# Will this change to a Trainium2 kernel pass its check?

The kernel runs 3 model parts in a row (swinl, fnetl, tinyllama) on the 8 cores of one Trainium2 chip. It is written with Tile and Bass and kept as a source tree under src/, which a build step joins into one file. The check builds it, runs it in the instruction-level simulator with the race detector on, and compares the outputs with a reference. The source before the change passes.

## The change

~~~diff
--- a/src/common/consts.py
+++ b/src/common/consts.py
@@ -6,6 +6,8 @@
     ("eighth", "x2", 16128, [128, 128], BF16),
     ("flip", "const", 768, [128, 32], BF16),
     ("ones", "const", 832, [1, 128], BF16),
+    ("pr_src", "const", 7520, [128, 2], F32),
+    ("pr_dst", "out", 9216, [128, 16], F32),
     ("neg_half", "const", 1088, [128, 2], F32),
     ("tiny", "const", 1120, [128, 8], F32),
     ("mean8", "const", 6656, [128, 128], F32),
@@ -20,6 +22,7 @@
     g, t, pool = k.nc.gpsimd, k.t, k.pool
     k.at["tiny"] = pool.mark(g.memset(t["tiny"][:], 0.0))
     g.memset(t["neg_half"][:], -0.5)
+    k.at["pr_src"] = pool.mark(g.memset(t["pr_src"][:], 0.0))
     k.at["ones"] = pool.mark(g.memset(t["ones"][:], 1.0))
     pool.then(g.memset(t["ident"][:], 0.0))
     k.at["ident"] = pool.mark(diagonal(k, t["ident"][:], -1, 0))
--- a/src/common/exchange.py
+++ b/src/common/exchange.py
@@ -10,4 +10,8 @@
         k.at[name] = got, i.ins.remote_sem_inc()
         k.at[name + "_sent"] = sent, k.nc.gpsimd.remote_dma_broadcast_local_sem_inc
         k.sent.append(k.at[name + "_sent"])
+    def probe(self, i, *marks):
+        k = self.k
+        self.send(f"probe{i}", k.t["pr_dst"][:, 2 * i : 2 * i + 2], k.t["pr_src"][:16, :], k.at["pr_src"], *marks, repeat="R b f -> S (R b) f")
+        k.pool.wait(k.at[f"probe{i}_sent"])
 
--- a/src/common/stream.py
+++ b/src/common/stream.py
@@ -32,6 +32,7 @@
             k.sp.wait((self.ring[i], 16 * turn))
         k.nc.sync.dma_start(out=dst, in_=src).then_inc(self.ring[i], 16)
         self.begun.append((self.ring[i], 16 * (turn + 1)))
+        self.last = (self.ring[i], 16 * (turn + 1))
         if name:
             k.at[name], self.begun = self.begun, []
         return name
--- a/src/schedule.py
+++ b/src/schedule.py
@@ -62,6 +62,7 @@
     nc.gpsimd.remote_dma_hostgen_rebase()
     ln_in.transposed(k)
     consts.windows(k)
+    k.exchange.probe(0, k.at["w_v"])
     k.rank_pool = nc.gpsimd.partition_id()
 def second_loads(k):
     swinl_loads.block(k, k.rank_pool, k.at["s2"])
@@ -72,7 +73,9 @@
     k.exchange.send("x_got", k.t["x_got"][:], k.t["x_own"][:], k.at["x_own"], rearrange="R (S b) f -> S (R b) f")
     nc.scalar.preload_act_table(ACT.Gelu_apprx_tanh)
     fnetl_loads.channels(k, "sin_d", k.pool_side, k.rank_pool)
+    k.exchange.probe(1, k.at["sin_t"])
     k.stream.pieces(3, k.at["mix_got2_sent"], k.at["x_got_sent"])
+    w3 = k.stream.last
     consts.one_hot(k, 7)
     tables.spread(k, 2)
     consts.mean8(k, 3)
@@ -92,6 +95,7 @@
     ln_mid.transposed(k)
     ln_mid.send(k, "h2c")
     ln_mid.to_channels(k)
+    k.exchange.probe(2, w3)
     tables.transpose(k, (4, 5, 6))
     warm(k, 10, 7, hot(k, "w_v"))
     ln_mid.send(k, "h2de", k.at["h2cg"])
@@ -99,7 +103,9 @@
     k.pe.wait(k.at["w_up1"])
     warm(k, 8, 7, hot(k))
     mlp.up(k, "c", (4, 5, 6))
+    w2 = k.stream.last
     mlp.down_channels(k, (0, 1, 7))
+    k.exchange.probe(3, w2)
     fourier.begin(k)
     mlp.up(k, "d", (4, 5, 6))
     warm(k, 2, 0, hot(k))
@@ -123,9 +129,12 @@
     tokens.add(k, "yf", 2, 3, 6)
     tokens.first(k, 2, 3, 6, tokens.nothing, tokens.nothing, lambda: mlp.down(k, "d", 0, 0, 3, k.act))
     k.stream.pieces(3, k.at["yf2"])
+    w3 = k.stream.last
     tokens.send_transposed(k, "xT2", "x1hi", "xT2", 2, 3, 7, k.dve)
+    k.exchange.probe(4, w3)
     tokens.low_part(k, 2)
     k.stream.pieces(6, k.at["xT2_sent"])
+    w6 = k.stream.last
     tokens.begin_first(k, 0, 2, 2)
     gate_up.fold(k, 0)
     mlp.up(k, "e", (4, 5, 0))
@@ -134,6 +143,7 @@
     fnetl_mlp.down(k, 2, 2, 4, both)
     fnetl_mlp.send(k, 2)
     tokens.send_transposed(k, "xT01", "x1hi", "xT01", 0, 2, 7, k.dve)
+    k.exchange.probe(5, w6)
     mlp.down(k, "d", 0, 1, 3, k.act)
     for j, (batch, i) in enumerate((("d", 1), ("d", 2), ("e", 0), ("e", 1))):
         for n in range(2):
@@ -161,7 +171,9 @@
             fnetl_mlp.down_half(k, a, 0, n, (6, 2)[a] + n)
         fnetl_mlp.send(k, a, k.at["z"])
     mlp.finish(k, 6, k.at["y0c0"], k.at["y0c1"])
+    k.exchange.probe(6, k.at["w_up7"])
     mlp.send_rows(k)
+    k.exchange.probe(7, k.at["w_dn3_5"])
     gate_up.fold(k, 5, 6, 7)
     gate_up.matmuls(k, range(4))
     inputs.rows(k, 3)
~~~

## Review

The diff adds eight probe sends that go through exchange.send in src/common/exchange.py with a repeat argument and a list of marks. How does send wait on its marks and allot its semaphores?

~~~text
$ cat -n src/common/exchange.py | sed -n '1,20p'
1	class Exchange:
2	    def __init__(self, k):
3	        self.k, self.n = k, 0
4	    def send(self, name, dst, src, *after, **form):
5	        k, tc = self.k, self.k.tc
6	        got, sent = tc.alloc_semaphore(f"got_{self.n}", fresh=True), tc.alloc_semaphore(f"sent_{self.n}")
7	        self.n += 1
8	        k.pool.wait(*after)
9	        i = k.nc.gpsimd.remote_dma_broadcast_einops(dst, src, remote_sem=got, local_sem=sent, **form)
10	        k.at[name] = got, i.ins.remote_sem_inc()
11	        k.at[name + "_sent"] = sent, k.nc.gpsimd.remote_dma_broadcast_local_sem_inc
12	        k.sent.append(k.at[name + "_sent"])
~~~

Lines 6 to 12 show that send waits on its marks on pool, takes one fresh and one ordinary semaphore by number n, files both counts in k.at and appends the sent count to k.sent. Ordering of the tiles is not shown. The names k.sent, alloc_semaphore and pool.wait come from those lines: where are k.sent, the semaphores and the wait method set or used across src?

~~~text
$ grep -rnE '\.sent\b|alloc_semaphore|Exchange|exchange\.send|def (wait|mark|then)|clear|_sem' src
src/swinl/mix.py:13:    k.exchange.send(f"mix_got{m}", t["mix_got"][:, m], t["mix"][:, m], k.at[f"mix{m}"], rearrange="R (S b) i c -> S (R b) i c")
src/swinl/ln_mid.py:58:    k.exchange.send(name + "g", dst, src, *marks, *after, repeat="R p c -> S p R c")
src/swinl/ln_mid.py:67:    k.exchange.send("x1o", t["x1o"][:], t["x1c"][80:128, :], k.at["x1c0"], k.at["x1c1"], rearrange="R (a b) (S c) -> S (R b) a c", sizes={"a": 3, "S": 8})
src/swinl/mlp.py:59:            k.exchange.send(f"redc{j // 2}", dst, src, done[-2:], rearrange="R (S b) f -> S (R b) f")
src/swinl/mlp.py:61:    k.exchange.send("red5", k.t["red5"][:], k.t["part5"][:], *(k.at[f"part5_{g}"] for g in range(5)), *after, rearrange="R (S b) g c -> S (R b) g c")
src/schedule.py:72:    k.exchange.send("x_got", k.t["x_got"][:], k.t["x_own"][:], k.at["x_own"], rearrange="R (S b) f -> S (R b) f")
src/common/stream.py:7:        self.ring = [k.tc.alloc_semaphore(f"load_{i}") for i in range(RING + HEAD)]
src/common/stream.py:42:        sem = self.k.tc.alloc_semaphore(f"{self.name}_{self.n}")
src/common/lanes.py:3:        self.e, self.sem, self.n, self.seen = engine, tc.alloc_semaphore(f"{name}_lane"), 0, {}
src/common/lanes.py:4:    def mark(self, inst):
src/common/lanes.py:8:    def wait(self, *marks):
src/common/lanes.py:17:    def then(self, inst):
src/common/exchange.py:1:class Exchange:
src/common/exchange.py:6:        got, sent = tc.alloc_semaphore(f"got_{self.n}", fresh=True), tc.alloc_semaphore(f"sent_{self.n}")
src/common/exchange.py:9:        i = k.nc.gpsimd.remote_dma_broadcast_einops(dst, src, remote_sem=got, local_sem=sent, **form)
src/common/exchange.py:10:        k.at[name] = got, i.ins.remote_sem_inc()
src/common/exchange.py:11:        k.at[name + "_sent"] = sent, k.nc.gpsimd.remote_dma_broadcast_local_sem_inc
src/common/exchange.py:12:        k.sent.append(k.at[name + "_sent"])
src/common/gather.py:8:    got, sent = k.tc.alloc_semaphore(f"{name}_got", fresh=True), k.tc.alloc_semaphore(f"{name}_sent")
src/common/gather.py:20:                g.remote_dma(dst, src, remote_sem=got, local_sem=sent, pid=pid, routing_id=rid, dma_engine_mask=mask)
src/common/gather.py:25:    k.sent.append((sent, 16 * n))
src/common/kernel.py:2:from src.common.exchange import Exchange
src/common/kernel.py:12:        self.t, self.dram, self.at, self.sent = {}, {}, {}, []
src/common/kernel.py:14:        self.stream, self.exchange = Stream(self), Exchange(self)
src/common/kernel.py:29:        for sem, n in self.sent:
src/tinyllama/down.py:25:    k.exchange.send(f"red3_{n}", t["red3"][:, c], t["part3"][32:, c], done, rearrange="R (S b) f -> S (R b) f")
src/tinyllama/down.py:36:    k.exchange.send("y2g", k.dram["y2g"][:, :].rearrange("t (n c) -> t n c", n=8), t["y2"][:], done, repeat="R (n b) f -> S (R b) n f", sizes={"n": 8})
src/tinyllama/inputs.py:45:    k.exchange.send("rms", t["rms"][:], own[:16, :], m, repeat="R b f -> S (R b) f")
src/fnetl/tokens.py:93:    k.exchange.send(name, to.rearrange("p r a c -> p r (a c)") if hi - lo > 1 else to, own, done, repeat="R p f -> S p R f")
src/fnetl/tokens.py:96:    k.exchange.send(f"y1g{a}", dst, k.t["y1o"][:, a, :], k.at[f"y1o{a}"], repeat="R (h b) c -> S (R b) h c", sizes={"h": 8})
src/fnetl/mlp.py:49:    k.exchange.send(f"red2_{a}", t["red2"][:, a, :], t["part2"][:, a, :], k.at[f"part2_{a}"], *after, rearrange="R (S b) f -> S (R b) f")
src/fnetl/fourier.py:35:    k.exchange.send("xrow", k.t["xrow"][:], k.t["xs"][:], k.at["xs"], rearrange="R (S b) a c -> S b a R c")
src/fnetl/fourier.py:65:    k.exchange.send(f"yf{a}", t["red2"][:, a, :], t["part2"][:, a, :], k.at[f"yf_part{a}"], *after, rearrange="R (S b) f -> S (R b) f")
~~~

The grep gives kernel.py line 29 as the place where src reads k.sent, lanes.py line 8 as wait, and the shape of the probe transfer also at inputs.py line 45. What does the end of the kernel wait for, in src/common/kernel.py?

~~~text
$ cat -n src/common/kernel.py | sed -n '1,60p'
1	from src.common.arena import Arena
2	from src.common.exchange import Exchange
3	from src.common.lanes import Lane
4	from src.common.stream import Side, Stream
5	class Kernel:
6	    def __init__(self, tc, ins):
7	        self.tc, self.nc, self.ins = tc, tc.nc, ins
8	        nc = tc.nc
9	        self.pe, self.act, self.dve = Lane(tc, nc.tensor, "pe"), Lane(tc, nc.scalar, "act"), Lane(tc, nc.vector, "dve")
10	        self.pool, self.sp = Lane(tc, nc.gpsimd, "pool"), Lane(tc, nc.sync, "sp")
11	        self.arena = Arena(nc)
12	        self.t, self.dram, self.at, self.sent = {}, {}, {}, []
13	        self.bank_free = {b: () for b in range(8)}
14	        self.stream, self.exchange = Stream(self), Exchange(self)
15	        self.act_side, self.pool_side, self.sp_side = Side(self, self.act, "aside"), Side(self, self.pool, "pside"), Side(self, self.sp, "sside")
16	    def put(self, plan):
17	        for name, zone, offset, shape, dtype in plan:
18	            self.t[name] = self.arena.put(name, zone, offset, shape, dtype)
19	    def put_dram(self, plan):
20	        for name, shape, dtype, shared in plan:
21	            self.dram[name] = self.nc.dram_tensor(name, list(shape), dtype, **(dict(addr_space="Shared") if shared else {}))
22	    def take(self, *banks):
23	        for b in banks:
24	            self.pe.wait(*self.bank_free[b])
25	    def give(self, marks, *banks):
26	        for b in banks:
27	            self.bank_free[b] = tuple(marks)
28	    def close(self, done, early):
29	        for sem, n in self.sent:
30	            self.pool.wait((sem, n))
31	        self.pool.mark(self.nc.gpsimd.memset(self.t["tiny"][:, 2:3], 0.0))
32	        early = dict(early)
33	        for name in list(early):
34	            for other in self.arena.aliases(name) if name in self.t else ():
35	                early.setdefault(other, early[name])
36	        rest = [self.arena.psum[:]] + [t[:] for n, t in self.t.items() if n not in early]
37	        for lane in (self.pe, self.act, self.dve, self.pool):
38	            done[lane.sem, lane.n] = list(rest)
39	        for name, marks in early.items():
40	            for sem, n in marks:
41	                done.setdefault((sem, n), []).append(self.t[name][:] if name in self.t else self.dram[name][:, :])
~~~

The earlier grep placed Lane.wait at src/common/lanes.py line 8 and a seen table at line 3, and the probe waits through it. How does wait filter marks, and does mark count the instructions that fill pr_src?

~~~text
$ cat -n src/common/lanes.py | sed -n '1,30p'
1	class Lane:
2	    def __init__(self, tc, engine, name):
3	        self.e, self.sem, self.n, self.seen = engine, tc.alloc_semaphore(f"{name}_lane"), 0, {}
4	    def mark(self, inst):
5	        inst.then_inc(self.sem, 1)
6	        self.n += 1
7	        return self.sem, self.n
8	    def wait(self, *marks):
9	        for m in marks:
10	            if isinstance(m, list):
11	                self.wait(*m)
12	                continue
13	            sem, n = m
14	            if self.seen.get(sem.num, 0) < n:
15	                self.e.wait_ge(sem, n)
16	                self.seen[sem.num] = n
17	    def then(self, inst):
18	        m = self.mark(inst)
19	        self.wait(m)
20	        return m
21	def copy(k, lane, dst, src):
22	    return lane.mark(k.nc.scalar.copy(dst, src) if lane is k.act else k.nc.vector.tensor_copy(dst, src))
~~~

Lanes lines 4 to 16 show that wait skips a mark when seen for that semaphore number is already as high, and mark counts one instruction. kernel.py lines 29 to 41 wait for the sent side, then release tiles on four lanes; no wait on probe arrivals stands there. How does lib define alloc_semaphore, fresh and the release of semaphores?

~~~text
$ grep -rnE 'def alloc_semaphore|fresh|free_semaphore|release_sem|clear_sem|def .*sem.*clear|remote_sem_inc|broadcast_local_sem_inc' lib/concourse
(library or docs, not printed)
~~~

The grep pointed to lib/concourse/tile_rust.pyi lines 734 to 751: a fresh semaphore takes an id outside a poison set, and a method counts the fresh ids left. The hits do not give the whole contract. What happens at close to a semaphore whose arrivals are not awaited?

~~~text
$ cat -n lib/concourse/tile_rust.pyi | sed -n '690,755p'
(library or docs, not printed)
~~~

Lines 734 to 747 say that such a semaphore is cleared and freed at the close of the context, unless free_semaphores has done so before that within a critical section; whether unawaited probe arrivals are ordered before that clear is open. The diff puts pr_src at const 7520 and pr_dst at out 9216. Which tiles of src are placed in the zones const and out?

~~~text
$ grep -rnE '"(const|out)", ?[0-9a-z]|"out"|"const"' src
src/swinl/plan.py:11:    ("colb", "const", 1152, [128, 48], BF16),
src/swinl/plan.py:12:    ("rows", "const", 1248, [6, 128], BF16),
src/swinl/plan.py:13:    ("cols", "const", 1504, [128, 60], F32),
src/swinl/plan.py:14:    ("b_o", "const", 1760, [1, 768], BF16),
src/swinl/plan.py:15:    ("b_dn1", "const", 3296, [1, 768], BF16),
src/swinl/plan.py:16:    ("st1", "const", 4832, [128, 2, 12], F32),
src/swinl/plan.py:17:    ("mv1", "const", 4928, [128, 2, 4], F32),
src/swinl/plan.py:18:    ("mx", "const", 4960, [128, 6, 4], F32),
src/swinl/plan.py:19:    ("rs", "const", 5056, [128, 3, 8], F32),
src/swinl/plan.py:20:    ("st2", "const", 5152, [128, 12], F32),
src/swinl/plan.py:21:    ("mv2", "const", 5216, [128, 4], F32),
src/common/arena.py:3:    "const": 7680,
src/common/arena.py:10:    "out": 13312,
src/common/consts.py:3:    ("ident", "const", 0, [128, 128], BF16),
src/common/consts.py:4:    ("wsel", "const", 256, [128, 256], BF16),
src/common/consts.py:7:    ("flip", "const", 768, [128, 32], BF16),
src/common/consts.py:8:    ("ones", "const", 832, [1, 128], BF16),
src/common/consts.py:9:    ("neg_half", "const", 1088, [128, 2], F32),
src/common/consts.py:10:    ("tiny", "const", 1120, [128, 8], F32),
src/common/consts.py:11:    ("mean8", "const", 6656, [128, 128], F32),
src/common/consts.py:12:    ("dev8", "const", 5600, [128, 128], F32),
src/tinyllama/plan.py:6:    ("g_rows", "const", 7168, [16, 128], BF16),
src/tinyllama/plan.py:7:    ("g_col", "const", 7424, [128, 16], F32),
src/tinyllama/plan.py:8:    ("ms", "const", 7488, [128, 8], F32),
src/fnetl/plan.py:11:    ("b_up2b", "const", 5280, [128, 4], BF16),
src/fnetl/plan.py:12:    ("b_up2", "const", 5312, [128, 4], F32),
src/fnetl/plan.py:30:    ("z_rows", "out", 7168, [128, 1024], BF16),
~~~

The list shows ms at const 7488 with 8 F32 columns, ending at 7520, the first byte of pr_src, and z_rows at out 7168 with 1024 BF16 columns, ending at 9216, the first byte of pr_dst. Do zones overlap in src/common/arena.py, and can tiles of another zone lie there?

~~~text
$ cat -n src/common/arena.py | sed -n '1,60p'
1	from src.common.types import F32
2	ZONES = {
3	    "const": 7680,
4	    "w_in": 24576,
5	    "w_o": 9216,
6	    "w_mlp1": 9216,
7	    "w_dft": 32768,
8	    "w_mlp2": 16384,
9	    "w_l3": 69632,
10	    "out": 13312,
11	    "x2": 27488,
12	}
13	class Arena:
14	    def __init__(self, nc):
15	        self.nc, at, self.base = nc, 0, {}
16	        total = sum(ZONES.values())
17	        self.slab = nc.alloc_sbuf_tensor("arena_slab", [128, total // 4], F32)
18	        start = nc.sbuf_base - total
19	        for zone, size in ZONES.items():
20	            self.base[zone] = start + at
21	            at += size
22	        self.psum = nc.alloc_psum_tensor("arena_psum", [128, 8 * 512], F32)
23	        self.span = {}
24	    def put(self, name, zone, offset, shape, dtype):
25	        size = 4 if dtype == F32 else 2
26	        for n in shape[1:]:
27	            size *= n
28	        assert offset % 32 == 0 and offset + size <= ZONES[zone], (name, offset, size)
29	        t = self.nc.alloc_sbuf_tensor_at(name, list(shape), dtype, offset=self.base[zone] + offset)
30	        self.span[name] = self.base[zone] + offset, self.base[zone] + offset + size
31	        return t
32	    def aliases(self, name):
33	        lo, hi = self.span[name]
34	        return [n for n, (a, b) in self.span.items() if n != name and a < hi and lo < b]
35	    def bank(self, b, n=1, dtype=F32):
36	        ap = self.psum[:, b * 512 : (b + n) * 512]
37	        return ap if dtype == F32 else ap.bitcast(dtype)
~~~

Arena lines 18 to 30 give each zone its own range and assert offset alignment and end; with the printed list pr_src and pr_dst start where ms and z_rows end, and no other listed tile reaches either. The diff takes w3, w2 and w6 from stream.last in src/schedule.py. What stands on pool and stream ahead of probes 4 to 7 and after the last probe?

~~~text
$ cat -n src/schedule.py | sed -n '115,194p'
115	    fourier.channels(k, 2, 0, both)
116	    fourier.send(k, 2)
117	    fourier.positions(k, 0, 2, 2, k.dve)
118	    warm(k, 5, 7, hot(k))
119	    tokens.begin_first(k, 2, 3, 6)
120	    for a in range(2):
121	        fourier.channels(k, a, (4, 0)[a], both)
122	        fourier.send(k, a)
123	    tokens.add(k, "yf", 2, 3, 6)
124	    tokens.first(k, 2, 3, 6, tokens.nothing, tokens.nothing, lambda: mlp.down(k, "d", 0, 0, 3, k.act))
125	    k.stream.pieces(3, k.at["yf2"])
126	    tokens.send_transposed(k, "xT2", "x1hi", "xT2", 2, 3, 7, k.dve)
127	    tokens.low_part(k, 2)
128	    k.stream.pieces(6, k.at["xT2_sent"])
129	    tokens.begin_first(k, 0, 2, 2)
130	    gate_up.fold(k, 0)
131	    mlp.up(k, "e", (4, 5, 0))
132	    tokens.add(k, "yf", 0, 2, 2)
133	    tokens.first(k, 0, 2, 2, lambda: fnetl_mlp.up(k, "xT2", (4, 5, 0, 1)), tokens.nothing, tokens.nothing)
134	    fnetl_mlp.down(k, 2, 2, 4, both)
135	    fnetl_mlp.send(k, 2)
136	    tokens.send_transposed(k, "xT01", "x1hi", "xT01", 0, 2, 7, k.dve)
137	    mlp.down(k, "d", 0, 1, 3, k.act)
138	    for j, (batch, i) in enumerate((("d", 1), ("d", 2), ("e", 0), ("e", 1))):
139	        for n in range(2):
140	            mlp.down(k, batch, i, n, (0, 1, 4, 5)[(2 * j + n) % 4], (k.act, k.dve)[n])
141	    for a in range(2):
142	        tokens.low_part(k, a)
143	    tokens.begin_second(k, 2, 3, 6)
144	    mlp.send_parts(k, k.at["red2_2"])
145	    tokens.add(k, "red2_", 2, 3, 6)
146	    tokens.second_statistics(k, 2, 3, 6, tokens.nothing, lambda: mlp.critical_rows(k, 0, 0), lambda: mlp.critical_rows(k, 1, 1))
147	    tokens.second(k, 2, 3, 6)
148	    warm(k, 2, 7, hot(k))
149	    tokens.send_transposed(k, "z", "y1o", "xT2", 2, 3, 7, k.dve)
150	    k.stream.pieces(1, k.at["red5_sent"])
151	    k.stream.until("w_dn3_5", k.at["z_sent"])
152	    inputs.squares(k)
153	    inputs.scale(k, 6)
154	    gate_up.fold(k, 1, 2)
155	    fnetl_mlp.up(k, "xT01", (2, 3, 0, 1))
156	def tinyllama(k):
157	    inputs.sort(k)
158	    gate_up.fold(k, 3, 4)
159	    for a in range(2):
160	        for n in range(2):
161	            fnetl_mlp.down_half(k, a, 0, n, (6, 2)[a] + n)
162	        fnetl_mlp.send(k, a, k.at["z"])
163	    mlp.finish(k, 6, k.at["y0c0"], k.at["y0c1"])
164	    mlp.send_rows(k)
165	    gate_up.fold(k, 5, 6, 7)
166	    gate_up.matmuls(k, range(4))
167	    inputs.rows(k, 3)
168	    gate_up.matmuls(k, (4, 5))
169	    gate_up.matmuls(k, (6, 7), (0,))
170	    gate_up.silu(k, 0)
171	    gate_up.matmuls(k, (6, 7), (1,))
172	    gate_up.silu(k, 1)
173	    down.residual(k, (0, 1))
174	    tokens.begin_second(k, 0, 2, 3)
175	    gate_up.transpose(k, 0, 2)
176	    down.residual(k, (2, 3))
177	    down.matmuls(k, range(3))
178	    gate_up.transpose(k, 1, 4)
179	    tokens.add(k, "red2_", 0, 2, 3)
180	    tokens.second_statistics(k, 0, 2, 3, lambda: down.matmuls(k, (3,)), lambda: down.matmuls(k, (4,)), lambda: down.matmuls(k, (5,)))
181	    tokens.second(k, 0, 2, 3)
182	    for a in range(2):
183	        tokens.send_rows(k, a)
184	    k.rank = k.nc.sync.partition_id()
185	    down.sums(k)
~~~

The diff's new self.last line stands in src/common/stream.py. Which waits stand ahead of a queued piece on sync, and can different increments meet a mark held in self.last?

~~~text
$ cat -n src/common/stream.py | sed -n '1,60p'
1	RING = 4
2	HEAD = 10
3	PIECE = 4096
4	class Stream:
5	    def __init__(self, k):
6	        self.k, self.n, self.queue, self.begun = k, 0, [], []
7	        self.ring = [k.tc.alloc_semaphore(f"load_{i}") for i in range(RING + HEAD)]
8	    def add(self, loads):
9	        for name, dst, src in loads:
10	            rows = dst.shape[1] if len(dst.shape) == 3 else 1
11	            step = rows
12	            while step > 1 and 2 * step * dst.shape[-1] > PIECE:
13	                step = -(-step // 2)
14	            for lo in range(0, rows, step):
15	                hi = min(lo + step, rows)
16	                part = (dst, src) if rows == 1 else (dst[:, lo:hi, :], src[:, lo:hi, :])
17	                self.queue.append((name if hi == rows else None, *part))
18	    def until(self, last, *after):
19	        self.k.sp.wait(*after)
20	        while self.issue() != last:
21	            pass
22	    def pieces(self, n, *after):
23	        self.k.sp.wait(*after)
24	        for _ in range(n):
25	            self.issue()
26	    def issue(self):
27	        k = self.k
28	        name, dst, src = self.queue.pop(0)
29	        i, turn = (RING + self.n, 0) if self.n < HEAD else ((self.n - HEAD) % RING, (self.n - HEAD) // RING)
30	        self.n += 1
31	        if turn:
32	            k.sp.wait((self.ring[i], 16 * turn))
33	        k.nc.sync.dma_start(out=dst, in_=src).then_inc(self.ring[i], 16)
34	        self.begun.append((self.ring[i], 16 * (turn + 1)))
35	        if name:
36	            k.at[name], self.begun = self.begun, []
37	        return name
38	class Side:
39	    def __init__(self, k, lane, name):
40	        self.k, self.lane, self.name, self.n = k, lane, name, 0
41	    def load(self, parts, *after):
42	        sem = self.k.tc.alloc_semaphore(f"{self.name}_{self.n}")
43	        self.n += 1
44	        self.lane.wait(*after)
45	        for dst, src in parts:
46	            self.lane.e.dma_start(out=dst, in_=src).then_inc(sem, 16)
47	        return sem, 16 * len(parts)
~~~

Stream lines 26 to 37 put a wait for the previous turn ahead of each load that reuses a ring semaphore (turn above 0), so a last mark meets one load; schedule lines 116 to 151 trace each stream wait after the send it names. Schedule shows row sends after probe 7. What does a broadcast's local semaphore prove about arrival at the peers?

~~~text
$ grep -rnE 'local_sem|remote_sem|remote_dma_broadcast|hostgen|in flight at|outlive' docs
(library or docs, not printed)
~~~

The docs hits include docs/trainium-docs/programming-models/02-tile.md lines 87 and 319 and the DMA page. What a local count proves about arrival was not shown. Does lib/concourse/bass.py say what the local and remote counts of a broadcast order, how its semaphores must be awaited, and how full its ring may get?

~~~text
$ grep -rnE 'local_sem.*(sent|read|land|arriv|complet|wait|after|once)|(land|arriv|deliver|complet).*(remote_sem|local_sem|semaphore)|must (wait|be waited)|ring.*(capacity|full|overflow|descriptors)|unawaited|remote_sem.*(wait|clear|end)' lib/concourse/bass.py
(library or docs, not printed)
~~~

The grep of lib/concourse/bass.py showed nothing on what a broadcast's local count proves, on its ring's limit or on awaiting arrivals, so those questions stay open. Placement and stream marks come out sound on the lines read. The probes' arrival counts carry no wait in the diff. Does the check accept the close of semaphores whose arrivals this core has not awaited?

## Verdict

1. The diff adds eight small broadcasts, pr_src to pr_dst. Pool waits for a load mark before each and for its sent count after it.
2. Memory: ms ends at 7488 + 32 = 7520, where pr_src starts; z_rows ends at 7168 + 2048 = 9216, where pr_dst starts. Arena lines 18 to 30 separate the zones. No sharing was found.
3. Load marks: stream lines 31 and 32 wait for the previous turn before reusing a ring semaphore, so a last mark names one load. Schedule lines 116 to 151 trace the awaited sends before their stream waits; a cycle is unlikely. Where w_up7 and sin_t are set was not read.
4. Semaphores: exchange lines 6 to 11 take a got and a sent semaphore per probe. Kernel lines 29 and 30 wait for sent counts; the diff adds no wait on a probe's got count. The library stub says that the close of the context clears and frees such a semaphore, unless free_semaphores has done so before that within a critical section.
5. Pr_dst stands in the rest list of kernel line 36, released on four lane marks, none of which names an arrival.
6. Against this, a peer waits for its sent count before later sends that this core may await. That orders arrival only if the local count proves delivery, which no printed line shows. This hazard remains open and weighs most: the peers' increments of got are likely unordered with its clear, a semaphore race.

Forecast: semaphore race.

## The check

~~~text
tile_stack_swinl_fnetl_tinyllama.py: 37 modules, 1571 lines
E   concourse.bass_interp.WorkerRaceCondition: Worker process crashed during simulation: 1 (exit code 1), 2 (exit code 1), 3 (exit code 1), 4 (exit code 1), 5 (exit code 1), 6 (exit code 1), 7 (exit code 1), 8 (exit code 1)
E   Worker 1 raised bass_rust.SemaphoreRace: Pool (I-3936) clears semaphore 126:got_0 from 16 to 0 but is not ordered after these increments of it, which may then land after it:
E     core 0 (I-397) (incremented it to 2)
E     core 4 (I-397) (incremented it to 4)
E     core 7 (I-397) (incremented it to 6)
E     core 3 (I-397) (incremented it to 8)
E     core 1 (I-397) (incremented it to 10)
E     core 2 (I-397) (incremented it to 12)
E     core 6 (I-397) (incremented it to 14)
E     core 5 (I-397) (incremented it to 16)
E   (The other workers' errors are in this exception's `raised`, and on stderr.)
1 failed
~~~

## Finding the cause

The check answers the question: it refuses the close, since Pool clears got_0 unordered after eight increments of 2 each. Exchange lines 6 to 12 and kernel.py lines 29 and 30 show that close waits for what stands in k.sent, which holds sent counts and no probe arrivals. Is the clear ordered once close also waits for each probe's got count?

The message names Pool instruction I-3936, which clears semaphore 126, got_0, from 16 to 0 without an order after the increments of cores 0 to 7, 2 from each, 8 * 2 = 16. Number 0 is the first send, so got_0 belongs to probe 0, which the change adds to src/schedule.py. Exchange line 6 allots it and line 10 files its arrival mark, but of its own got and sent marks the new probe method waits only for the sent one. Close in src/common/kernel.py lines 29 and 30 also waits only for marks in k.sent, where line 12 of exchange.py puts the sent mark. The sent waits of the peers therefore do not order the arrivals before this core's clear. The other probes are built alike and likely have the same gap.

~~~diff
--- a/src/common/exchange.py
+++ b/src/common/exchange.py
@@ -14,4 +14,5 @@
         k = self.k
         self.send(f"probe{i}", k.t["pr_dst"][:, 2 * i : 2 * i + 2], k.t["pr_src"][:16, :], k.at["pr_src"], *marks, repeat="R b f -> S (R b) f")
         k.pool.wait(k.at[f"probe{i}_sent"])
+        k.sent.append(k.at[f"probe{i}"])
 
~~~

The check likely passes. At close, Pool waits for each probe's got count, so the eight cores' increments and their writes to pr_dst come before the clear of these semaphores. Each probe keeps its place and its sent wait, and no new wait stands in the middle of the kernel.

~~~text
tile_stack_swinl_fnetl_tinyllama.py: 37 modules, 1572 lines
Relative error of output 0 in the simulator: 4.289e-03
Relative error of output 1 in the simulator: 5.456e-03
Relative error of output 2 in the simulator: 6.962e-03
1 passed
~~~

## Why

For each of the eight probes, send in src/common/exchange.py allots a got and a sent semaphore. Of these two, the probe method waited only for sent, and close in src/common/kernel.py waited for the marks in k.sent, which held no probe's got mark. The check raised SemaphoreRace: Pool's clear of got_0 from 16 to 0 was not ordered after the increments of cores 0 to 7. With each probe's got mark appended to k.sent, so that Pool waits for it in close, the check passed. The patch covered all eight probes at once, so the runs do not isolate probes 1 to 7.

In these runs, Pool's waits for the probes' sent counts did not order the clear of got_0 after its increments, while the version whose close also waited for the probes' got counts passed.

Read before the verdict: src/common/exchange.py:1-20, src/common/kernel.py:1-60, src/common/lanes.py:1-30, lib/concourse/tile_rust.pyi:690-755, src/common/arena.py:1-60, src/schedule.py:115-194, src/common/stream.py:1-60.
